# Will this change to a Trainium2 kernel pass its check?

The kernel runs 3 model parts in a row (gptneo, yuan, nllbd) on the 8 cores of one Trainium2 chip. It is written with Tile and Bass and kept as a source tree under src/, which a build step joins into one file. The check builds it, runs it in the instruction-level simulator with the race detector on, and compares the outputs with a reference. The source before the change passes.

## The change

~~~diff
--- a/src/nllbd/loads.py
+++ b/src/nllbd/loads.py
@@ -10,10 +10,11 @@
 def _whole(k, name, v, n):
     w = k.ins["nllbd_" + v].rearrange("(k p) n -> p k n", p=128)
     return [k.stream.load(name, w[:, t, :], lambda x: x[:, t, :]) for t in range(n)]
-def memory(k, after):
-    k.sp.wait(*after)
+def first(k, after):
+    return _tiled(k, ("q", "k", "v"), after)
+def memory(k):
     _whole(k, "n_mem", "mem", MEM_TILES)
-    _tiled(k, ("q", "k", "v", "ck", "cv"))
+    _tiled(k, ("ck", "cv"))
 def self_weights(k, after):
     k.sp.wait(*after)
     line = _line(k, "n_bo", "o")
--- a/src/nllbd/raw.py
+++ b/src/nllbd/raw.py
@@ -5,9 +5,10 @@
 from src.nllbd.config import TILES, TURN_BANKS, WARM_BANK
 from src.nllbd.residual import banks
 HALF = TILES // 2
-def constants(k, which, names, at, bank):
+def constants(k, which, names, at, bank, landed=()):
     nc, pe, n = k.nc, k.pe, 128 * len(names)
     out = k.bank(bank)
+    pe.wait(*landed)
     for dest, vector in (("n_gw", "nllbd_g_" + which), ("n_bw", "nllbd_b_" + which)):
         col, _ = GAINS[vector]
         for j, name in enumerate(names):
--- a/src/schedule.py
+++ b/src/schedule.py
@@ -67,16 +67,17 @@
             mixed = values.chunk(k, c, landed[c], weights)
             if c % values.HALF == values.HALF - 1:
                 values.finish(k, c // values.HALF, mixed)
+        self_weights = n_loads.first(k, (projected, scored, kept[-1]))
         y_loads.out_weights(k, mixed)
-        n_loads.memory(k, (projected, scored, kept[-1]))
-        warm.run(k, WARM_BANK, 44)
+        n_loads.memory(k)
+        raw.constants(k, "a", self_in.NAMES, 0, PRODUCT_BANK, self_weights)
+        warm.run(k, WARM_BANK, 16)
     x.gather(k.arena.peek("mix")[:], k.arena.peek("y_mt")[:].rearrange("e h t -> e (h t)"))
     with k.stage("yuan_out"):
         claim.run(k)
         out.run(k)
         residual.begin(k)
         shifted = raw.shift_by(k, [k.sb("y0")[:, c * 512:c * 512 + 512] for c in range(2)], None)
-        raw.constants(k, "a", self_in.NAMES, 0, PRODUCT_BANK)
         memory_turned = memory.turned(k)
     x.gather(k.arena.peek("y1")[:], k.arena.peek("y_ys")[:])
     with k.stage("nllbd_self"):
~~~

## Review

The diff moves raw.constants into the previous stage in src/schedule.py and splits n_loads.memory in src/nllbd/loads.py. This look reads the source around that hunk: which stages, loads, gathers and waits stand before and after the moved calls, and where are projected, scored and kept produced?

~~~text
$ cat -n src/schedule.py | sed -n '30,108p'
30	        h = g_norm.run(k, landed, spread, ident)
31	        k.table("gelu")
32	        hid, up_read = up.run(k, h, ups)
33	        key_loads = [y_loads.cache(k, "k", c, (up_read,)) for c in range(AHEAD)]
34	        y_loads.weights(k)
35	        k.table("exp")
36	        vectors.spread_late(k, late, TURN_BANKS[0])
37	        down.run(k, hid, downs)
38	    x.swap_rows(k.arena.peek("parts0")[:], k.arena.peek("g_part")[:])
39	    free, turned = {}, []
40	    with k.stage("yuan_keys"):
41	        landed = key_loads + [y_loads.cache(k, "k", c, ()) for c in range(AHEAD, CHUNKS)]
42	        for c in range(EARLY):
43	            turned.append(keys.turn_chunk(k, c, landed[c], free))
44	    with k.stage("gptneo_sum"):
45	        reduce.run(k)
46	    x.gather_rows(k.arena.peek("y0")[:], k.arena.peek("g_ys")[:])
47	    with k.stage("yuan"):
48	        for c in range(EARLY, AHEAD):
49	            turned.append(keys.turn_chunk(k, c, landed[c], free))
50	        warm.run(k, WARM_BANK, 48)
51	        tiles, root = y_norm.run(k)
52	        qk, v, projected = project.run(k, tiles, root)
53	        turned.append(keys.turn_chunk(k, AHEAD, landed[AHEAD], free))
54	        qt, new = rope.run(k, qk)
55	        k.pool.wait(projected)
56	        memory.clear(k)
57	        emptied, kept = [], []
58	        for c in range(CHUNKS):
59	            if len(turned) < CHUNKS:
60	                turned.append(keys.turn_chunk(k, len(turned), landed[len(turned)], free))
61	            scored = scores.chunk(k, c, turned[c][0], qt, emptied, kept)
62	        landed = [y_loads.cache(k, "v", c, (turned[c][1],)) for c in range(CHUNKS)]
63	        normed, diag = soften.rows(k, kept[-1], new)
64	        weights = soften.columns(k, normed)
65	        values.begin(k, v, diag)
66	        for c in range(CHUNKS):
67	            mixed = values.chunk(k, c, landed[c], weights)
68	            if c % values.HALF == values.HALF - 1:
69	                values.finish(k, c // values.HALF, mixed)
70	        y_loads.out_weights(k, mixed)
71	        n_loads.memory(k, (projected, scored, kept[-1]))
72	        warm.run(k, WARM_BANK, 44)
73	    x.gather(k.arena.peek("mix")[:], k.arena.peek("y_mt")[:].rearrange("e h t -> e (h t)"))
74	    with k.stage("yuan_out"):
75	        claim.run(k)
76	        out.run(k)
77	        residual.begin(k)
78	        shifted = raw.shift_by(k, [k.sb("y0")[:, c * 512:c * 512 + 512] for c in range(2)], None)
79	        raw.constants(k, "a", self_in.NAMES, 0, PRODUCT_BANK)
80	        memory_turned = memory.turned(k)
81	    x.gather(k.arena.peek("y1")[:], k.arena.peek("y_ys")[:])
82	    with k.stage("nllbd_self"):
83	        ready = residual.add_first(k)
84	        line = n_loads.self_weights(k, ready[:1])
85	        self_mix.mask(k)
86	        self_mix.run(k, *self_in.run(k, *raw.turned(k, "a", ready, shifted, 10)))
87	        residual.add_bias(k, "n_bo", line)
88	    x.gather(k.arena.peek("mixa")[:], k.arena.peek("n_mt")[:])
89	    with k.stage("nllbd_memory"):
90	        memory.projected(k, memory_turned)
91	        raw.constants(k, "c", ("cq",), 384, PRODUCT_BANK)
92	        warm.run(k, PRODUCT_BANK, 8)
93	    with k.stage("nllbd_cross"):
94	        come, ready = residual.add_projected(k, "mixa", "n_wo")
95	        line = n_loads.cross_weights(k, (come,))
96	        shifted = raw.shift_by(k, residual.banks(k)[:1], ready[0])
97	        cross.run(k, *raw.turned(k, "c", ready, shifted, 8))
98	        residual.add_bias(k, "n_bco", line)
99	        warm.run(k, PRODUCT_BANK, 24)
100	    nc.sync.dma_start(out=outs[0][:, :], in_=k.arena.peek("y0")[:])
101	    x.gather(k.arena.peek("mixc")[:], k.arena.peek("n_mt")[:])
102	    with k.stage("yuan_rows"):
103	        finish.yuan(k)
104	    with k.stage("nllbd_mlp"):
105	        come, ready = residual.add_projected(k, "mixc", "n_wco")
106	        w_up, w_down = n_loads.mlp_weights(k, (come,))
107	        tiles = rows.normed(k, residual.banks(k), "m", ready)
108	        mlp.down(k, mlp.up(k, tiles, w_up), w_down)
~~~

Lines 70-79 show the order before the change: out_weights, then n_loads.memory, then the gather at line 73, then raw.constants at line 79. The diff puts the q, k and v loads ahead of out_weights and raw.constants ahead of the gather. Possible hazards: PRODUCT_BANK still in use by values or warm, weight bytes overwritten early, constants destinations shared, a queue count changed. From the diff hunk: what do _tiled and _whole load, return and wait on?

~~~text
$ cat -n src/nllbd/loads.py | sed -n '1,50p'
1	from src.nllbd.config import HIDDEN, MEM_TILES, TILES
2	def shards(cols, rows, vec):
3	    out = {"nllbd_w_" + n: cols for n in ("q", "k", "v", "cq", "ck", "cv", "up")}
4	    out.update({"nllbd_b_" + n: vec for n in ("q", "k", "v", "cq", "ck", "cv", "up", "down")})
5	    return {**out, "nllbd_w_down": rows}
6	def _tiled(k, names, after=()):
7	    return [k.stream.load("n_w" + n, k.ins["nllbd_w_" + n].rearrange("(p k) n -> p k n", k=TILES), after=after) for n in names]
8	def _line(k, name, v):
9	    return k.stream.load(name, k.ins["nllbd_b_" + v].rearrange("(a n) -> a n", a=1))
10	def _whole(k, name, v, n):
11	    w = k.ins["nllbd_" + v].rearrange("(k p) n -> p k n", p=128)
12	    return [k.stream.load(name, w[:, t, :], lambda x: x[:, t, :]) for t in range(n)]
13	def memory(k, after):
14	    k.sp.wait(*after)
15	    _whole(k, "n_mem", "mem", MEM_TILES)
16	    _tiled(k, ("q", "k", "v", "ck", "cv"))
17	def self_weights(k, after):
18	    k.sp.wait(*after)
19	    line = _line(k, "n_bo", "o")
20	    _whole(k, "n_wo", "w_o", TILES)
21	    _tiled(k, ("cq",))
22	    return line
23	def cross_weights(k, after):
24	    k.sp.wait(*after)
25	    line = _line(k, "n_bco", "co")
26	    _whole(k, "n_wco", "w_co", TILES)
27	    return line
28	def mlp_weights(k, after):
29	    up = k.stream.load("n_up", k.ins["nllbd_w_up"].rearrange("(p k) n -> p k n", k=TILES), after=after)
30	    return up, _whole(k, "n_down", "w_down", HIDDEN)
~~~

The hunk at src/schedule.py line 79 calls raw.constants, whose file the diff names. This look asks which engines constants uses, which tiles it reads and writes, what it waits on, and which bank its products land in.

~~~text
$ cat -n src/nllbd/raw.py | sed -n '1,62p'
1	from src.common import evac, norm, turn, warm
2	from src.common.consts import EPS
3	from src.common.kinds import FN, OP
4	from src.common.vectors import GAINS, ROWS, gain
5	from src.nllbd.config import TILES, TURN_BANKS, WARM_BANK
6	from src.nllbd.residual import banks
7	HALF = TILES // 2
8	def constants(k, which, names, at, bank):
9	    nc, pe, n = k.nc, k.pe, 128 * len(names)
10	    out = k.bank(bank)
11	    for dest, vector in (("n_gw", "nllbd_g_" + which), ("n_bw", "nllbd_b_" + which)):
12	        col, _ = GAINS[vector]
13	        for j, name in enumerate(names):
14	            w, part = k.sb("n_w" + name), out[:, j * 128:j * 128 + 128]
15	            for t in range(TILES):
16	                v = k.sb("gains_b")[:, col + t:col + t + 1].broadcast_to([128, 128])
17	                m = nc.tensor.matmul(out=part, lhsT=v, rhs=w[:, t, :], start=j == t == 0, stop=False, skip_group_check=True)
18	            if dest == "n_bw" and name != "v":
19	                row = ROWS["nllbd_b_" + name]
20	                pick = k.sb("ident")[0:10, row:row + 1].broadcast_to([10, 128])
21	                m = nc.tensor.matmul(out=part, lhsT=pick, rhs=k.sb("bias_rows1")[:], start=False, stop=False, skip_group_check=True)
22	        p = evac.copy(k, k.dve, k.sb(dest)[:, at:at + n], out[:, 0:n], pe.mark(m))
23	        pe.wait(p)
24	def shift_by(k, rows, ready):
25	    nc, dve, stat = k.nc, k.dve, k.sb("n_shift")
26	    for i, piece in enumerate(rows):
27	        dve.wait(ready)
28	        p = dve.mark(nc.vector.bn_stats(out=stat[:, 4 + 6 * i:10 + 6 * i], in_=piece))
29	    dve.wait(p)
30	    dve.wait(dve.mark(nc.vector.bn_aggr(out=stat[:, 0:2], in_=stat[:, 4:4 + 6 * len(rows)])))
31	    return dve.mark(nc.vector.tensor_scalar(out=stat[:, 2:3], in0=stat[:, 0:1], scalar1=-1.0, scalar2=None, op0=OP.mult))
32	def turned(k, which, ready, shifted, warmth):
33	    nc, act, dve = k.nc, k.act, k.dve
34	    x, xb, h, stat, shift = banks(k), k.sb("n_xn"), k.sb("n_h"), k.sb("n_stat"), k.sb("n_shift")
35	    halves = [xb[:, 0:512], xb[:, 512:1024]]
36	    dve.wait(ready[0], shifted)
37	    first = dve.mark(nc.vector.tensor_scalar(out=halves[0], in0=x[0], scalar1=shift[:, 0:1], scalar2=None, op0=OP.subtract))
38	    act.wait(ready[1], shifted)
39	    second = act.mark(nc.scalar.activation(out=halves[1], in_=x[1], func=FN.Identity, bias=shift[:, 2:3], scale=1.0))
40	    warm.run(k, WARM_BANK, warmth)
41	    k.pe.wait(first, second)
42	    low = turn.blocks(k, TURN_BANKS[0], [xb[:, t::TILES] for t in range(HALF)])
43	    high = turn.blocks(k, TURN_BANKS[1], [xb[:, t::TILES] for t in range(HALF, TILES)])
44	    p = norm.moments(k, halves, stat, [first, second])
45	    dve.wait(p)
46	    minus = dve.mark(nc.vector.tensor_scalar(out=stat[:, 3:4], in0=stat[:, 0:1], scalar1=-1.0, scalar2=None, op0=OP.mult))
47	    g = gain(k, "nllbd_g_" + which)
48	    tiles = turn.scaled_dve(k, TURN_BANKS[0], h, g[:, 0:HALF], None, low) + turn.scaled_act(k, TURN_BANKS[1], h[:, HALF:TILES, :], g[:, HALF:TILES], None, high)
49	    return tiles, minus, norm.inverse_root(k, stat[:, 2:3], stat[:, 1:2], EPS["nllbd"], p)
50	def products(k, tiles, names, out, landed):
51	    for j, name in enumerate(names):
52	        k.pe.wait(landed)
53	        for t in range(TILES):
54	            k.pe.wait(tiles[t])
55	            m = k.nc.tensor.matmul(out=out[:, j * 128:j * 128 + 128], lhsT=k.sb("n_h")[:, t, :], rhs=k.sb("n_w" + name)[:, t, :],
56	                                   start=j == t == 0, stop=t == TILES - 1, skip_group_check=True)
57	    return k.pe.mark(m)
58	def applied(k, out, product, at, n, ready, minus, root):
59	    nc, dve, stat, t = k.nc, k.dve, k.sb("n_stat"), k.sb("n_t")[:, 0:n]
60	    dve.wait(ready, minus)
61	    p = dve.mark(nc.vector.scalar_tensor_tensor(out=t, in0=k.sb("n_gw")[:, at:at + n], scalar=stat[:, 3:4], in1=product, op0=OP.mult, op1=OP.add))
62	    dve.wait(p, root)
~~~

Raw.constants waits on PE for landed and writes n_gw and n_bw through dve; _tiled hands after to k.stream.load. Which file defines load, and where else are n_gw, n_bw, n_wq, n_wk, n_wv, n_mem and gains_b placed or mentioned?

~~~text
$ grep -rnE 'def load\(|"n_gw"|"n_bw"|"n_w[qkv]"|"n_mem"|"gains_b"|"bias_rows1"|PRODUCT_BANK|WARM_BANK *=|TURN_BANKS *=' src
src/gptneo/config.py:5:TURN_BANKS = (2, 3)
src/nllbd/self_in.py:4:from src.nllbd.config import PRODUCT_BANK, SCALE, TURN_BANKS
src/nllbd/self_in.py:8:    out = k.bank(PRODUCT_BANK)[:, 0:384]
src/nllbd/raw.py:11:    for dest, vector in (("n_gw", "nllbd_g_" + which), ("n_bw", "nllbd_b_" + which)):
src/nllbd/raw.py:16:                v = k.sb("gains_b")[:, col + t:col + t + 1].broadcast_to([128, 128])
src/nllbd/raw.py:18:            if dest == "n_bw" and name != "v":
src/nllbd/raw.py:21:                m = nc.tensor.matmul(out=part, lhsT=pick, rhs=k.sb("bias_rows1")[:], start=False, stop=False, skip_group_check=True)
src/nllbd/raw.py:61:    p = dve.mark(nc.vector.scalar_tensor_tensor(out=t, in0=k.sb("n_gw")[:, at:at + n], scalar=stat[:, 3:4], in1=product, op0=OP.mult, op1=OP.add))
src/nllbd/raw.py:63:    return dve.mark(nc.vector.scalar_tensor_tensor(out=out, in0=t, scalar=stat[:, 2:3], in1=k.sb("n_bw")[:, at:at + n], op0=OP.mult, op1=OP.add))
src/nllbd/self_mix.py:3:from src.nllbd.config import PRODUCT_BANK, SELF_BANK, SELF_MIX, SELF_TURN
src/nllbd/self_mix.py:11:    warm.run(k, PRODUCT_BANK, 10)
src/nllbd/cross.py:3:from src.nllbd.config import CROSS_BANKS, CROSS_MIX, CROSS_TURN, MEM_TILES, PRODUCT_BANK, TURN_BANKS
src/nllbd/cross.py:6:    out = k.bank(PRODUCT_BANK)[:, 0:128]
src/nllbd/cross.py:12:    warm.run(k, PRODUCT_BANK, 10)
src/nllbd/config.py:6:TURN_BANKS = (2, 3)
src/nllbd/config.py:9:PRODUCT_BANK = 6
src/nllbd/config.py:13:WARM_BANK = 7
src/nllbd/plan.py:6:    arena.plan("near", 0, ("n_mem", [128, 3, 1024], BF), ("n_memt", [128, 8, 384], BF), ("n_ck", [128, 2, 384], BF), ("n_cv", [128, 3, 2, 128], BF),
src/nllbd/plan.py:11:               ("n_gw", [128, 512], F32), ("n_bw", [128, 512], F32), ("n_t", [128, 384], F32), ("n_qkv", [128, 384], BF), ("n_bck", [128, 1], F32))
src/nllbd/memory.py:6:    mem, memt, points = k.sb("n_mem"), k.sb("n_memt"), []
src/nllbd/loads.py:15:    _whole(k, "n_mem", "mem", MEM_TILES)
src/schedule.py:6:from src.nllbd.config import PRODUCT_BANK, UP_BANKS, WARM_BANK
src/schedule.py:79:        raw.constants(k, "a", self_in.NAMES, 0, PRODUCT_BANK)
src/schedule.py:91:        raw.constants(k, "c", ("cq",), 384, PRODUCT_BANK)
src/schedule.py:92:        warm.run(k, PRODUCT_BANK, 8)
src/schedule.py:99:        warm.run(k, PRODUCT_BANK, 24)
src/common/stream.py:12:    def load(self, name, source, part=None, after=(), run=None):
src/common/vectors.py:10:    arena.plan("fixed", 2336, ("gains_b", [128, 96], BF), ("gains", [128, 96], F32), ("bias_rows0", [8, 128], BF), ("bias_rows1", [10, 128], BF),
src/common/vectors.py:14:    out = [("gains_b", cols(*GAINS[v]), k.ins[v].rearrange("(p k) -> p k", k=GAINS[v][1])) for v in names if v in GAINS]
src/common/vectors.py:36:    dve.mark(nc.vector.tensor_copy(out=k.sb("gains")[:, 0:EARLY_GAINS], in_=k.sb("gains_b")[:, 0:EARLY_GAINS]))
src/common/vectors.py:44:    p = pe.mark(nc.tensor.transpose(out=turned, in_=k.sb("bias_rows1")[:], identity=k.sb("ident")[0:10, 0:10]))
src/common/vectors.py:46:    dve.mark(nc.vector.tensor_copy(out=k.sb("gains")[:, EARLY_GAINS:96], in_=k.sb("gains_b")[:, EARLY_GAINS:96]))
src/build.py:158:def load(name):
src/yuan/config.py:12:TURN_BANKS = (6, 7)
~~~

The grep placed n_mem at src/nllbd/plan.py line 6, n_gw and n_bw at line 11, PRODUCT_BANK at 6 and load at src/common/stream.py line 12; yuan TURN_BANKS also name bank 6. What offsets do the n_ weights, n_gw and n_bw get?

~~~text
$ cat -n src/nllbd/plan.py | sed -n '1,30p'
1	from src.common.kinds import BF, F32
2	KB = 1024
3	def place(arena):
4	    arena.plan("keys", 0, *((f"n_w{n}", [128, 8, 128], BF) for n in ("q", "k", "v", "cq", "ck", "cv")), ("n_wo", [128, 8, 1024], BF),
5	               ("n_wco", [128, 8, 1024], BF), ("n_up", [128, 8, 512], BF), ("n_down", [128, 4, 1024], BF), ("n_bo", [1, 1024], BF), ("n_bco", [1, 1024], BF))
6	    arena.plan("near", 0, ("n_mem", [128, 3, 1024], BF), ("n_memt", [128, 8, 384], BF), ("n_ck", [128, 2, 384], BF), ("n_cv", [128, 3, 2, 128], BF),
7	               ("n_kp", [128, 2, 128], BF), ("n_vp", [128, 2, 128], BF))
8	    arena.plan("flow", 0, ("n_xn", [128, 1024], BF), ("n_h", [128, 8, 128], BF), ("n_q", [128, 128], BF), ("n_e", [128, 2, 384], F32), ("n_p", [128, 2, 384], BF),
9	               ("n_pt", [128, 6, 128], BF), ("n_mt", [128, 128], BF), ("n_hid", [128, 4, 128], BF), ("n_part", [128, 8, 128], BF), ("n_ys", [128, 128], BF),
10	               ("n_out0", [128, 512], BF), ("n_out1", [128, 512], BF), ("n_y1", [128, 2048], BF), ("n_stat", [128, 32], F32), ("n_shift", [128, 16], F32),
11	               ("n_gw", [128, 512], F32), ("n_bw", [128, 512], F32), ("n_t", [128, 384], F32), ("n_qkv", [128, 384], BF), ("n_bck", [128, 1], F32))
12	    arena.plan("mail", 16 * KB, ("mixa", [128, 8, 128], BF), ("mixc", [128, 8, 128], BF), ("parts1", [128, 8, 128], BF), ("y2", [128, 8, 128], BF))
~~~

The plan of src/nllbd/plan.py uses regions by name, as its line 6 showed for near. Which other tiles does the whole of src/ put into each arena region, and at which offsets?

~~~text
$ grep -rnE 'arena\.plan\(|arena\.(at|region|peek|place)|^ {15,}\("[a-z]+_?[a-z0-9_]*", \[|def plan|"(near|far|fixed)"' src
src/gptneo/plan.py:3:    arena.plan("flow", 0, ("g_up", [128, 16, 1024], BF), ("g_down", [128, 8, 2048], BF))
src/gptneo/plan.py:4:    arena.plan("work", 0, ("g_x", [128, 2048], BF), ("g_xn", [128, 2048], BF), ("g_h", [128, 16, 128], BF))
src/gptneo/plan.py:5:    arena.plan("work", 12 * 1024, ("g_stat", [128, 28], F32))
src/gptneo/plan.py:6:    arena.plan("work", 4 * 1024, ("g_part", [128, 2048], BF), ("g_hid", [128, 8, 128], BF))
src/gptneo/plan.py:7:    arena.plan("work", 12 * 1024, ("g_ys", [16, 2048], BF))
src/gptneo/plan.py:8:    arena.plan("mail", 0, ("parts0", [128, 2048], BF), ("y0", [128, 2048], BF))
src/nllbd/plan.py:4:    arena.plan("keys", 0, *((f"n_w{n}", [128, 8, 128], BF) for n in ("q", "k", "v", "cq", "ck", "cv")), ("n_wo", [128, 8, 1024], BF),
src/nllbd/plan.py:5:               ("n_wco", [128, 8, 1024], BF), ("n_up", [128, 8, 512], BF), ("n_down", [128, 4, 1024], BF), ("n_bo", [1, 1024], BF), ("n_bco", [1, 1024], BF))
src/nllbd/plan.py:6:    arena.plan("near", 0, ("n_mem", [128, 3, 1024], BF), ("n_memt", [128, 8, 384], BF), ("n_ck", [128, 2, 384], BF), ("n_cv", [128, 3, 2, 128], BF),
src/nllbd/plan.py:7:               ("n_kp", [128, 2, 128], BF), ("n_vp", [128, 2, 128], BF))
src/nllbd/plan.py:8:    arena.plan("flow", 0, ("n_xn", [128, 1024], BF), ("n_h", [128, 8, 128], BF), ("n_q", [128, 128], BF), ("n_e", [128, 2, 384], F32), ("n_p", [128, 2, 384], BF),
src/nllbd/plan.py:9:               ("n_pt", [128, 6, 128], BF), ("n_mt", [128, 128], BF), ("n_hid", [128, 4, 128], BF), ("n_part", [128, 8, 128], BF), ("n_ys", [128, 128], BF),
src/nllbd/plan.py:10:               ("n_out0", [128, 512], BF), ("n_out1", [128, 512], BF), ("n_y1", [128, 2048], BF), ("n_stat", [128, 32], F32), ("n_shift", [128, 16], F32),
src/nllbd/plan.py:11:               ("n_gw", [128, 512], F32), ("n_bw", [128, 512], F32), ("n_t", [128, 384], F32), ("n_qkv", [128, 384], BF), ("n_bck", [128, 1], F32))
src/nllbd/plan.py:12:    arena.plan("mail", 16 * KB, ("mixa", [128, 8, 128], BF), ("mixc", [128, 8, 128], BF), ("parts1", [128, 8, 128], BF), ("y2", [128, 8, 128], BF))
src/schedule.py:38:    x.swap_rows(k.arena.peek("parts0")[:], k.arena.peek("g_part")[:])
src/schedule.py:46:    x.gather_rows(k.arena.peek("y0")[:], k.arena.peek("g_ys")[:])
src/schedule.py:73:    x.gather(k.arena.peek("mix")[:], k.arena.peek("y_mt")[:].rearrange("e h t -> e (h t)"))
src/schedule.py:81:    x.gather(k.arena.peek("y1")[:], k.arena.peek("y_ys")[:])
src/schedule.py:88:    x.gather(k.arena.peek("mixa")[:], k.arena.peek("n_mt")[:])
src/schedule.py:100:    nc.sync.dma_start(out=outs[0][:, :], in_=k.arena.peek("y0")[:])
src/schedule.py:101:    x.gather(k.arena.peek("mixc")[:], k.arena.peek("n_mt")[:])
src/schedule.py:110:    nc.sync.dma_start(out=outs[1][:, :], in_=k.arena.peek("n_y1")[:])
src/schedule.py:111:    x.swap(k.arena.peek("parts1")[:], k.arena.peek("n_part")[:])
src/schedule.py:114:    x.gather(k.arena.peek("y2")[:], k.arena.peek("n_ys")[:])
src/schedule.py:118:        engine.dma_start(out=outs[2][:, c * 512:c * 512 + 512], in_=k.arena.peek(f"n_out{c}")[:])
src/common/arena.py:7:    "near": 32 * KB,
src/common/arena.py:10:    "fixed": 7 * KB,
src/common/arena.py:21:    def plan(self, region, at, *rows):
src/common/stream.py:19:        tensor = k.arena.peek(name)
src/common/stream.py:29:            t = tensors.setdefault(name, k.arena.peek(name))
src/common/consts.py:6:    arena.plan("fixed", 0, ("ident_f", [128, 128], F32), ("ident", [128, 128], BF), ("eighth", [128, 128], BF), ("fold_f", [128, 2 * SPAN], F32), ("fold", [128, 2 * SPAN], BF), ("blocks", [128, RUN], F32),
src/common/consts.py:7:               ("mask", [128, 256], BF), ("ones", [1, 128], BF), ("slots_f", [128, 16], F32), ("slots", [128, 16], BF), ("eps", [128, 2], F32), ("pad", [128, 2], F32))
src/common/vectors.py:10:    arena.plan("fixed", 2336, ("gains_b", [128, 96], BF), ("gains", [128, 96], F32), ("bias_rows0", [8, 128], BF), ("bias_rows1", [10, 128], BF),
src/common/vectors.py:11:               ("biases", [128, 18], F32), ("turn_row", [1, 128], BF), ("turn", [128, 128], F32), ("g_bd", [4, 512], BF), ("n_bd", [1, 128], BF))
src/common/exchange.py:6:            replica_groups=EVERY, shared_outs=[k.arena.peek(name)[:] for name in boxes], sems=sends))
src/common/kernel.py:23:        self.lists(point, *(self.arena.peek(n) for n in names))
src/common/kernel.py:44:            used = [self.arena.peek(n) for n in sorted(self.arena.used - self.named)] + [self.banks.banks[i] for i in sorted(self.banks.used)]
src/yuan/plan.py:5:    arena.plan("flow", 0, *((f"y_kv{c}", [128, BLOCKS, 128], BF) for c in range(CHUNKS)))
src/yuan/plan.py:6:    arena.plan("keys", 0, ("y_kt", [128, CHUNKS * BLOCKS, 128], BF))
(51 lines in all)
~~~

The grep gave src/common/stream.py line 12 as the definition of load, which the new first calls through _tiled. How does load treat after, which queue issues the transfer, and which semaphore and count does it return?

~~~text
$ cat -n src/common/stream.py | sed -n '1,45p'
1	from src.common.lane import Point
2	RING = 12
3	class Stream:
4	    def __init__(self, k):
5	        self.k = k
6	        self.sems = [k.tc.alloc_semaphore(f"load{i}") for i in range(RING)]
7	        self.groups = {}
8	        self.turn = 0
9	        self.restart()
10	    def restart(self):
11	        self.counts = [0] * RING
12	    def load(self, name, source, part=None, after=(), run=None):
13	        k, slot = self.k, self.turn % RING
14	        self.turn += 1
15	        sem = self.sems[slot]
16	        if self.counts[slot]:
17	            k.sp.wait(Point(sem, self.counts[slot], k.section))
18	        k.sp.wait(*after)
19	        tensor = k.arena.peek(name)
20	        k.nc.sync.dma_start(out=part(tensor) if part else tensor[:], in_=source, max_dma_last_dim=run).then_inc(sem, 16)
21	        self.counts[slot] += 16
22	        point = Point(sem, self.counts[slot], k.section)
23	        k.lists(point, tensor)
24	        return point
25	    def group(self, label, engine, loads):
26	        k, tensors = self.k, {}
27	        sem = self.groups[label] = k.tc.alloc_semaphore(label)
28	        for name, part, source in loads:
29	            t = tensors.setdefault(name, k.arena.peek(name))
30	            engine.dma_start(out=part(t), in_=source).then_inc(sem, 16)
31	        point = Point(sem, 16 * len(loads), k.section)
32	        k.lists(point, *tensors.values())
33	        return point
~~~

The load lines answer the queue question: load waits on sync, then counts 16 on a ring of 12. The plan grep showed y_kv chunks in flow and y_kt in keys, overlapping by region with n_gw and n_wq. Which yuan tiles share those bytes, and at which offsets?

~~~text
$ cat -n src/yuan/plan.py | sed -n '1,30p'
1	from src.common.kinds import BF, F32
2	from src.yuan.config import BLOCKS, CHUNKS, GROUPS, PACK, RUN, SPAN
3	KB = 1024
4	def place(arena):
5	    arena.plan("flow", 0, *((f"y_kv{c}", [128, BLOCKS, 128], BF) for c in range(CHUNKS)))
6	    arena.plan("keys", 0, ("y_kt", [128, CHUNKS * BLOCKS, 128], BF))
7	    arena.plan("keys", 44 * KB, ("y_pn", [128, RUN, PACK, 2, SPAN], BF))
8	    arena.plan("near", 0, *((f"y_w{n}", [128, 16, 256], BF) for n in "qkvo"))
9	    arena.plan("near", 16 * KB, ("y_blk", [128, PACK, 2, RUN, GROUPS], BF))
10	    arena.plan("work", 0, ("y_h", [128, 16, 128], BF), ("y_qk", [128, 4, 2, 64], F32), ("y_t1", [128, 4, 2, 64], F32), ("y_t2", [128, 4, 2, 64], F32),
11	               ("y_rot", [128, 4, 2, 64], BF), ("y_qt", [128, 128, 2], BF), ("y_dg", [128, 2, 128], BF), ("y_pe", [128, RUN, 2, SPAN], F32),
12	               ("y_mt", [128, 2, 128], BF), ("y_vnew", [128, 2, 128], BF), ("y_ys", [128, 256], BF))
13	    arena.plan("work", 0, ("y_high", [128, RUN, GROUPS, PACK], BF), ("y_low", [128, RUN, GROUPS, PACK], BF))
14	    arena.plan("near", 0, ("y_own0", [128, BLOCKS, PACK, 2], F32), ("y_own1", [128, BLOCKS, PACK, 2], F32), ("y_sum", [128, BLOCKS, PACK], F32))
15	    arena.plan("work", 6 * KB, ("y_sq1", [128, 1024], BF), ("y_sq2", [128, 1024], BF))
16	    arena.plan("fixed", 7 * KB - 64, ("y_stat", [128, 16], F32))
17	    arena.plan("mail", 8 * KB, ("mix", [128, 8, 256], BF), ("y1", [128, 8, 256], BF))
~~~

The diff shows values.chunk and values.finish just before the moved calls, and the listing of src/schedule.py has values.begin, scores.chunk, soften and keys.turn_chunk earlier in the same stage. Which banks and tiles does src/yuan use, and where does PE or dve touch bank 6 or the flow tiles?

~~~text
$ grep -rnE 'bank|k\.sb\(|wait\(|mark\(|^def |CHUNKS =|BLOCKS =|stream\.load|matmul|transpose' src/yuan
src/yuan/norm.py:6:def run(k):
src/yuan/norm.py:8:    x, h, stat = k.sb("y0"), k.sb("y_h"), k.sb("y_stat")
src/yuan/norm.py:11:    a = act.mark(nc.scalar.activation(out=k.sb("y_sq1")[:], in_=x[:, 0:1024], func=FN.Square, accum_out=stat[:, 0:1]))
src/yuan/norm.py:12:    p = dve.mark(nc.vector.scalar_tensor_tensor(out=k.sb("y_sq2")[:], in0=x[:, 1024:2048], scalar=1.0, in1=x[:, 1024:2048],
src/yuan/norm.py:14:    dve.wait(a, p)
src/yuan/norm.py:15:    p = dve.mark(nc.vector.tensor_tensor(out=stat[:, 3:4], in0=stat[:, 0:1], in1=stat[:, 1:2], op=OP.add))
src/yuan/config.py:2:CHUNKS = 8
src/yuan/config.py:8:BLOCKS = PER_CHUNK * RUN
src/yuan/values.py:4:def bank(k, half):
src/yuan/values.py:5:    return k.bank(MIX_BANKS[half])[:, 0:128].rearrange("e (t h) -> e t h", h=2)
src/yuan/values.py:6:def begin(k, v_ready, dg_ready):
src/yuan/values.py:7:    k.pe.wait(v_ready, dg_ready)
src/yuan/values.py:10:            k.nc.tensor.matmul(out=bank(k, half)[:, :, i], lhsT=k.sb("y_vnew")[:, i, :], rhs=k.sb("y_dg")[:, i, half * 64:half * 64 + 64],
src/yuan/values.py:12:def chunk(k, c, landed, weights):
src/yuan/values.py:13:    v, blk, out = k.sb(f"y_kv{c}"), k.sb("y_blk"), bank(k, c // HALF)
src/yuan/values.py:14:    k.pe.wait(landed, weights[c // HALF])
src/yuan/values.py:18:        m = k.nc.tensor.matmul(out=out[:, at:at + PACK, :].rearrange("e b h -> e (b h)"), lhsT=v[:, j, :],
src/yuan/values.py:21:    p = k.pe.mark(m)
src/yuan/values.py:24:def finish(k, half, ready):
src/yuan/values.py:25:    out = k.sb("y_mt")[:, :, half * 64:half * 64 + 64].rearrange("e h t -> e t h")
src/yuan/values.py:26:    p = evac.copy(k, k.dve, out, bank(k, half), ready)
src/yuan/project.py:3:def run(k, tiles, root):
src/yuan/project.py:5:    h, w = k.sb("y_h"), [k.sb("y_w" + n) for n in "qkv"]
src/yuan/project.py:6:    out = [k.bank(QK_BANK)[:, 0:256], k.bank(QK_BANK)[:, 256:512], k.bank(V_BANK)[:, 0:256]]
src/yuan/project.py:8:        pe.wait(tiles[t])
src/yuan/project.py:10:            m = nc.tensor.matmul(out=out[i], lhsT=h[:, t, :], rhs=w[i][:, t, :], start=t == 0 and i != 1, stop=t == TILES - 1, skip_group_check=True)
src/yuan/project.py:11:    done, r = pe.mark(m), k.sb("y_stat")[:, 2:3]
src/yuan/project.py:13:    act.wait(done, root)
src/yuan/project.py:14:    qk = act.mark(nc.scalar.activation(out=k.sb("y_qk")[:].rearrange("p a b c -> p (a b c)"), in_=k.bank(QK_BANK), func=FN.Copy, scale=r))
src/yuan/project.py:15:    dve.wait(done, root)
src/yuan/project.py:16:    v = dve.mark(nc.vector.tensor_scalar(out=k.sb("y_vnew")[:].rearrange("p a b -> p (a b)"), in0=out[2], scalar1=r, scalar2=None, op0=OP.mult))
src/yuan/rope.py:4:def run(k, ready):
src/yuan/rope.py:6:    qk, t1, t2, rot, stat, angle = (k.sb(n) for n in ("y_qk", "y_t1", "y_t2", "y_rot", "y_stat", "turn"))
src/yuan/rope.py:8:    dve.wait(ready)
src/yuan/rope.py:9:    dve.mark(nc.vector.tensor_tensor(out=t1[:], in0=qk[:], in1=cos, op=OP.mult))
src/yuan/rope.py:10:    dve.wait(dve.mark(nc.vector.tensor_tensor(out=t2[:], in0=qk[:], in1=sin, op=OP.mult)))
src/yuan/rope.py:11:    dve.mark(nc.vector.tensor_tensor(out=rot[:, :, 0, :], in0=t1[:, :, 0, :], in1=t2[:, :, 1, :], op=OP.subtract))
src/yuan/rope.py:12:    turned = dve.mark(nc.vector.tensor_tensor(out=rot[:, :, 1, :], in0=t1[:, :, 1, :], in1=t2[:, :, 0, :], op=OP.add))
src/yuan/rope.py:13:    k.pe.wait(turned)
src/yuan/rope.py:15:    dve.wait(q)
(105 lines in all)
~~~

The plan lines answer: y_kt lies at keys 0 under n_wq, y_kv in flow under n_gw (offset sum 20416). Open hazards: bank 6 against MIX_BANKS and turn banks; y_kt readers. Which banks and y_kt accesses, and which chunk sizes, do the src/yuan lines name?

~~~text
$ grep -rnE 'BANK|y_kt|^(RUN|PER_CHUNK|PACK|SPAN|GROUPS|HALF|AHEAD|EARLY) =|scored|y_kv|return |emptied|pe\.wait\((d|v|w|e|f|t)' src/yuan
src/yuan/norm.py:5:from src.yuan.config import TILES, TURN_BANKS
src/yuan/norm.py:9:    low = turn.blocks(k, TURN_BANKS[0], [x[:, t::TILES] for t in range(8)])
src/yuan/norm.py:10:    high = turn.blocks(k, TURN_BANKS[1], [x[:, t::TILES] for t in range(8, 16)])
src/yuan/norm.py:18:    tiles = turn.scaled_dve(k, TURN_BANKS[0], h, g[:, 0:8], None, low) + turn.scaled_act(k, TURN_BANKS[1], h[:, 8:16, :], g[:, 8:16], None, high)
src/yuan/norm.py:19:    return tiles, root
src/yuan/config.py:3:RUN = 8
src/yuan/config.py:4:PACK = RUN // 2
src/yuan/config.py:5:SPAN = 128 // RUN
src/yuan/config.py:6:GROUPS = 128 // PACK
src/yuan/config.py:7:PER_CHUNK = GROUPS // CHUNKS
src/yuan/config.py:11:KEY_BANKS = (0, 1, 2, 3)
src/yuan/config.py:12:TURN_BANKS = (6, 7)
src/yuan/config.py:13:QK_BANK, V_BANK, Q_BANK = 4, 5, 6
src/yuan/config.py:14:SCORE_BANKS = (4, 5)
src/yuan/config.py:15:FOLD_BANK, BACK_BANKS = 6, (7, 4)
src/yuan/config.py:16:MIX_BANKS = (0, 1)
src/yuan/config.py:17:OUT_BANK = 2
src/yuan/values.py:2:from src.yuan.config import BLOCKS, CHUNKS, MIX_BANKS, PACK, PER_CHUNK, RUN
src/yuan/values.py:3:HALF = CHUNKS // 2
src/yuan/values.py:5:    return k.bank(MIX_BANKS[half])[:, 0:128].rearrange("e (t h) -> e t h", h=2)
src/yuan/values.py:7:    k.pe.wait(v_ready, dg_ready)
src/yuan/values.py:13:    v, blk, out = k.sb(f"y_kv{c}"), k.sb("y_blk"), bank(k, c // HALF)
src/yuan/values.py:22:    k.ends(p, f"y_kv{c}")
src/yuan/values.py:23:    return p
src/yuan/project.py:2:from src.yuan.config import QK_BANK, TILES, V_BANK
src/yuan/project.py:6:    out = [k.bank(QK_BANK)[:, 0:256], k.bank(QK_BANK)[:, 256:512], k.bank(V_BANK)[:, 0:256]]
src/yuan/project.py:8:        pe.wait(tiles[t])
src/yuan/project.py:14:    qk = act.mark(nc.scalar.activation(out=k.sb("y_qk")[:].rearrange("p a b c -> p (a b c)"), in_=k.bank(QK_BANK), func=FN.Copy, scale=r))
src/yuan/project.py:17:    return qk, v, done
src/yuan/rope.py:3:from src.yuan.config import Q_BANK, SCALE
src/yuan/rope.py:13:    k.pe.wait(turned)
src/yuan/rope.py:14:    q = turn.blocks(k, Q_BANK, [rot[:, i].rearrange("p a b -> p (a b)") for i in range(2)])
src/yuan/rope.py:16:    pq = k.half(Q_BANK)[:, 0:256].rearrange("e (h t) -> e h t", h=2)
src/yuan/rope.py:23:    return qt, new
src/yuan/plan.py:5:    arena.plan("flow", 0, *((f"y_kv{c}", [128, BLOCKS, 128], BF) for c in range(CHUNKS)))
src/yuan/plan.py:6:    arena.plan("keys", 0, ("y_kt", [128, CHUNKS * BLOCKS, 128], BF))
src/yuan/soften.py:3:from src.yuan.config import BACK_BANKS, FOLD_BANK, GROUPS, PACK, RUN, SCALE, SPAN
src/yuan/soften.py:6:    s = k.bank(FOLD_BANK)[:, 0:256].rearrange("p (a h s) -> p a h s", a=RUN, h=2)
src/yuan/soften.py:15:    warm.run(k, BACK_BANKS[0], 12)
src/yuan/soften.py:33:    return p, d
(69 lines in all)
~~~

The plan grep pointed to src/common/kernel.py lines 23 and 44 for lists and the stage's used tiles. How does a stage gather its tiles, and may n_gw, n_bw and the n_w weights be used in the yuan stage beside y_kv and y_kt in the same bytes?

~~~text
$ cat -n src/common/kernel.py | sed -n '1,75p'
1	from contextlib import contextmanager
2	from src.common.arena import Arena
3	from src.common.banks import Banks
4	from src.common.lane import Lane
5	from src.common.stream import Stream
6	class Kernel:
7	    def __init__(self, tc, ins, outs, stack):
8	        nc = tc.nc
9	        self.tc, self.nc, self.ins, self.outs = tc, nc, ins, outs
10	        self.arena, self.banks = Arena(nc, stack), Banks(nc)
11	        self.sb, self.bank, self.half = self.arena.__getitem__, self.banks.floats, self.banks.halves
12	        self.pe, self.act = Lane(tc, "pe", nc.tensor), Lane(tc, "act", nc.scalar)
13	        self.dve, self.pool = Lane(tc, "dve", nc.vector), Lane(tc, "pool", nc.gpsimd)
14	        self.sp = Lane(tc, "sp", nc.sync)
15	        self.lanes = [self.pe, self.act, self.dve, self.pool, self.sp]
16	        self.section, self.done = 0, None
17	        self.stream = Stream(self)
18	        self.tables = {"exp": "natural_log_exp_and_others", "gelu": "gelu_apprx_tanh_and_others"}
19	    def lists(self, point, *tensors):
20	        self.done.setdefault((point.sem, point.value), []).extend(t[:] for t in tensors)
21	    def ends(self, point, *names):
22	        self.named.update(names)
23	        self.lists(point, *(self.arena.peek(n) for n in names))
24	    def set_apart(self):
25	        if (self.dve.sem, self.dve.count) in self.done:
26	            self.dve.mark(self.nc.vector.memset(self.sb("pad")[:, 0:1], 0.0))
27	        if (self.act.sem, self.act.count) in self.done:
28	            self.act.mark(self.nc.scalar.copy(out=self.sb("pad")[:, 1:2], in_=self.sb("eps")[:, 0:1]))
29	    def table(self, which):
30	        self.nc.scalar.preload_act_table_set(self.tables[which])
31	    @contextmanager
32	    def stage(self, name):
33	        self.section += 1
34	        self.done, self.named = {}, set()
35	        for lane in self.lanes:
36	            lane.restart(self.section)
37	        self.stream.restart()
38	        self.arena.used.clear()
39	        self.banks.used.clear()
40	        with self.tc.tile_critical(name=name, done=self.done):
41	            yield
42	            self.set_apart()
43	            last = [(lane.sem, lane.count) for lane in self.lanes if lane.count]
44	            used = [self.arena.peek(n) for n in sorted(self.arena.used - self.named)] + [self.banks.banks[i] for i in sorted(self.banks.used)]
45	            for key in last:
46	                self.done.setdefault(key, []).extend(t[:] for t in used)
~~~

The kernel lines answer in part: used tiles that ends has not named are listed under each lane's last point; these lines do not settle whether overlapping tiles may be used within a stage. Config shows bank 6 as FOLD_BANK, MIX_BANKS 0 and 1. Which instructions read bank 6 in soften, touch y_kt, follow out_weights, or belong to claim?

~~~text
$ grep -rnE 'claim|FOLD_BANK\)|[(=]s[][,).]|in[01]?_?=s\b|def out_weights|"y_wo"|"y_kt"|scored|def (columns|rows|finish)|pe\.wait\((done|p|e|sums|ready|exp|a)\b|memset\(' src
src/gptneo/norm.py:10:    k.pe.wait(p, ident)
src/nllbd/self_in.py:10:    k.pe.wait(p)
src/nllbd/mixing.py:18:        k.pe.wait(p)
src/nllbd/raw.py:23:        pe.wait(p)
src/nllbd/self_mix.py:9:    m = k.nc.tensor.matmul(out=s, lhsT=k.sb("n_q")[:], rhs=k.sb("n_kp")[:].rearrange("p h r -> p (h r)"), start=False, stop=True)
src/nllbd/cross.py:11:    ready = [pe.mark(nc.tensor.matmul(out=s[i], lhsT=k.sb("n_q")[:], rhs=k.sb("n_ck")[:, i, :], start=True, stop=True)) for i in range(2)]
src/nllbd/mlp.py:29:            k.pe.wait(ready[m], landed[m])
src/nllbd/claim.py:5:        p = k.dve.mark(k.nc.vector.memset(_corner(k.sb(n)), 0.0))
src/nllbd/memory.py:14:        p = k.pool.mark(k.nc.gpsimd.memset(k.sb(n)[:], 0.0))
src/schedule.py:7:from src.nllbd import claim, cross, finish, loads as n_loads, memory, mlp, plan as n_plan, raw, residual, rows, self_in, self_mix
src/schedule.py:61:            scored = scores.chunk(k, c, turned[c][0], qt, emptied, kept)
src/schedule.py:71:        n_loads.memory(k, (projected, scored, kept[-1]))
src/schedule.py:75:        claim.run(k)
src/common/soft.py:2:def rows(k, scores, e, out, stat, ready, shared=None):
src/common/turn.py:5:        t = k.nc.tensor.transpose(out=turned[:, i * 128:i * 128 + 128], in_=s, identity=k.sb("ident")[:])
src/common/consts.py:11:    p = pool.mark(nc.gpsimd.memset(ident_f[:], 0.0))
src/common/consts.py:15:    dve.mark(nc.vector.memset(k.sb("ones")[:], 1.0))
src/common/consts.py:16:    dve.mark(nc.vector.memset(k.sb("eps")[:, 0:1], 1e-5))
src/common/consts.py:17:    dve.mark(nc.vector.memset(k.sb("eps")[:, 1:2], 1e-6))
src/common/consts.py:29:    p = pool.mark(nc.gpsimd.memset(mask[:], 0.0))
src/common/kernel.py:26:            self.dve.mark(self.nc.vector.memset(self.sb("pad")[:, 0:1], 0.0))
src/build.py:123:            inner = [s for s in scopes if not isinstance(s, frozenset)] + [mine]
src/build.py:134:            inner = [s for s in scopes if not isinstance(s, frozenset)] + [mine]
src/yuan/values.py:24:def finish(k, half, ready):
src/yuan/plan.py:6:    arena.plan("keys", 0, ("y_kt", [128, CHUNKS * BLOCKS, 128], BF))
src/yuan/soften.py:4:def rows(k, kept, new):
src/yuan/soften.py:6:    s = k.bank(FOLD_BANK)[:, 0:256].rearrange("p (a h s) -> p a h s", a=RUN, h=2)
src/yuan/soften.py:12:            m = nc.tensor.matmul(out=s[:, a].rearrange("p h s -> p (h s)"), lhsT=k.sb(n)[:, a].rearrange("p n b -> p (n b)"), rhs=k.sb("fold")[:],
src/yuan/soften.py:16:    dve.wait(dve.mark(nc.vector.tensor_reduce(out=top, in_=s.rearrange("p a h s -> p h a s"), axis=AX.XY, op=OP.max)))
src/yuan/soften.py:22:        act.mark(nc.scalar.activation(out=e[:, :, i, :], in_=s[:, :, i, :], func=FN.Exp, bias=low[:, i:i + 1], scale=SCALE, accum_out=total[:, i:i + 1]))
src/yuan/soften.py:34:def columns(k, ready):
src/yuan/soften.py:36:    k.pe.wait(ready)
src/yuan/scores.py:4:    nc, dve, pool, kt, qt = k.nc, k.dve, k.pool, k.sb("y_kt"), k.sb("y_qt")
src/yuan/loads.py:6:def out_weights(k, mixed):
src/yuan/loads.py:9:        k.stream.load("y_wo", w[:, j, :], lambda t: t[:, j, :])
src/yuan/loads.py:11:    k.stream.group("heads", k.nc.scalar, [("y_wo", lambda t, j=j: t[:, j, :], w[:, j, :]) for j in range(half, TILES)])
src/yuan/out.py:4:    nc, mix, wo, out = k.nc, k.sb("mix"), k.sb("y_wo"), k.bank(OUT_BANK)[:, 0:256]
src/yuan/keys.py:6:    kv, kt = k.sb(f"y_kv{c}"), k.sb("y_kt")
src/yuan/keys.py:18:            k.ends(read, "y_kt")
~~~

The grep showed bank 6 read at soften.py lines 16 and 22, with PE waiting on ready at line 36; out_weights loads y_wo in a loop at loads.py line 9. It did not show claim's name list or the line marking scored. Those two and ring reuse stay open. Does the changed kernel pass?

## Verdict

1. The change issues the n_wq, n_wk and n_wv loads before out_weights and runs raw.constants in stage yuan, behind a new PE wait on those loads.
2. Weights: n_wq to n_wv lie at keys 0, under y_kt. The old loads came after out_weights(mixed). Now stream.py line 18 makes sync wait on projected, scored and kept[-1]. These likely cover the last y_kt read; the marking lines were not read. The landing is covered by pe.wait(*landed), which replaces the stage boundary.
3. Constants: n_gw starts at flow 2048+2048+256+3072+1536+1536+256+1024+2048+256+1024+1024+4096+128+64 = 20416 and n_bw ends at 24512, inside y_kv2 (16384 to 24576). Values.py line 18 reads y_kv on PE earlier, and dve writes only after pe.mark (raw.py line 22).
4. Bank 6: soften.py lines 16 and 22 read FOLD_BANK; PE waits at line 36, likely behind those reads. MIX_BANKS are 0 and 1.
5. Ring: later loads may reuse a slot of q, k or v, but stream.py line 17 waits for the earlier count first, so the first increment meets the PE wait. No wait cycle appears: sync needs nothing from constants.
6. Weighs most, and open: claim.py line 5 clears corners after constants now. Its list was not read; the grep for quoted n_gw did not hit it. Likely harmless.

Forecast: passes.

## The check

~~~text
tile_stack_gptneo_yuan_nllbd.py: 49 modules, 1178 lines
Relative error of output 0 in the simulator: 2.825e-03
Relative error of output 1 in the simulator: 4.173e-03
Relative error of output 2 in the simulator: 6.424e-03
1 passed
~~~

## What the pass rests on

The run answered that the changed kernel passes, with errors of 2.825e-03, 4.173e-03 and 6.424e-03. The wait on landed in raw.constants is the candidate for what carries the pass. Which lines of lib/concourse name RaceCondition or the check for conflicting and uninitialized reads?

~~~text
$ grep -rnE 'RaceCondition|potentially conflicting|uninitialized' lib/concourse
(library or docs, not printed)
~~~

Removing the wait on landed would matter only if no other wait on PE meets the three weight loads. Which further lines of src/yuan/loads.py load the v chunks and out weights, and on what do they wait?

~~~text
$ grep -rnE . src/yuan/loads.py
1:from src.yuan.config import CHUNKS, PER_CHUNK, RUN, TILES
2:def shards(cols, heads):
3:    return {"yuan_w_q": cols, "yuan_w_k": cols, "yuan_w_v": cols, "yuan_w_o": cols, "yuan_k_past": heads, "yuan_v_past": heads}
4:def weights(k):
5:    return [k.stream.load("y_w" + n, k.ins["yuan_w_" + n].rearrange("(p k) n -> p (k n)", k=TILES), lambda t: t[:].rearrange("p k n -> p (k n)"), run=1024) for n in "qkv"]
6:def out_weights(k, mixed):
7:    w, half = k.ins["yuan_w_o"].rearrange("(k e) n -> e k n", e=128), TILES // 2
8:    for j in range(half):
9:        k.stream.load("y_wo", w[:, j, :], lambda t: t[:, j, :])
10:    k.act.wait(mixed)
11:    k.stream.group("heads", k.nc.scalar, [("y_wo", lambda t, j=j: t[:, j, :], w[:, j, :]) for j in range(half, TILES)])
12:def cache(k, which, c, after):
13:    source = k.ins[f"yuan_{which}_past"].rearrange("(c n b) h (s r) e -> c (b h s) n (r e)", c=CHUNKS, n=PER_CHUNK, r=RUN)
14:    return k.stream.load(f"y_kv{c}", source[c], lambda t: t[:].rearrange("p (n r) e -> p n (r e)", r=RUN), after=after)
~~~

The trace left claim's list of names and the line that marks scored open. This look asks for the whole of src/nllbd/claim.py: which tiles does it clear, and is n_gw or n_bw among them?

~~~text
$ grep -rnE . src/nllbd/claim.py
1:ON_DVE = ("n_stat", "n_xn", "n_h", "n_q", "n_p", "n_pt", "n_mt", "n_hid", "n_part", "n_ys", "n_out0", "n_out1", "n_t", "n_qkv")
2:ON_ACT = ("n_e", "n_xn", "n_h", "n_hid", "n_part")
3:def run(k):
4:    for n in ON_DVE:
5:        p = k.dve.mark(k.nc.vector.memset(_corner(k.sb(n)), 0.0))
6:    k.act.wait(p)
7:    for n in ON_ACT:
8:        k.act.mark(k.nc.scalar.copy(out=_corner(k.sb(n)), in_=k.sb("eps")[:, 0:1]))
9:def _corner(tensor):
10:    flat = tensor[:] if len(tensor.shape) == 2 else tensor[:].rearrange("p a b -> p (a b)")
11:    return flat[:, 0:1]
~~~

The claim lines closed the open point of the trace: n_gw and n_bw are not in either list. The load lines showed mixed waited on act at line 10, not on sync. Does PE reading n_wq, n_wk and n_wv without the wait on landed fail, and under which name?

The line pe.wait(*landed) in raw.constants orders the PE matmuls that read n_wq, n_wk and n_wv after the three sync loads that write them. Both now stand in stage yuan, so no stage boundary separates them. The values waits meet the y_kv loads, which use other ring slots, and likely nothing else on PE meets the weight loads. Without the line, the matmul at raw.py line 17 of the unchanged numbering reads n_wq with no order against its DMA write, so a data race is to be reported.

~~~diff
--- a/src/nllbd/raw.py
+++ b/src/nllbd/raw.py
@@ -8,7 +8,6 @@
 def constants(k, which, names, at, bank, landed=()):
     nc, pe, n = k.nc, k.pe, 128 * len(names)
     out = k.bank(bank)
-    pe.wait(*landed)
     for dest, vector in (("n_gw", "nllbd_g_" + which), ("n_bw", "nllbd_b_" + which)):
         col, _ = GAINS[vector]
         for j, name in enumerate(names):
~~~

The build should succeed, and the run should stop with a RaceCondition between the DMA write of n_wq (or n_wk, n_wv) and the PE matmul in raw.constants that reads it.

~~~text
tile_stack_gptneo_yuan_nllbd.py: 49 modules, 1177 lines
E   concourse.bass_interp.WorkerRaceCondition: Worker process crashed during simulation: 1 (exit code 1), 2 (exit code 1), 3 (exit code 1), 4 (exit code 1), 5 (exit code 1), 6 (exit code 1), 7 (exit code 1), 8 (exit code 1)
E   Worker 1 raised bass_rust.RaceCondition: Single-core race (core 0)
E   READ(timed_kernel/n_wq_164) without proper synchronization with prior op WRITE(timed_kernel/n_wq_164) that updates load1 to 64, but this READ only waited on load1 >= 48. The prior op is SDMA packets on HWDGE queue of SP (qSPDynamicHW) engines 0,1,2,3,4,5,6,7,8,9,10,11,12,13,14,15 (#37 on engine 0).
E   Prior Instruction I-1876 :  SP DMACopy wait:S[dve]>=82 out=[dt.bfloat16@timed_kernel/n_wq_164_set:[[1024, 128], [1, 1024]]] in=[dt.bfloat16@nllbd_w_q_set:[[1024, 128], [1, 1024]]] queue=qSPDynamicHW mode=Copy oob_is_err=True cce_op=AluOpType.bypass single_packet=False ant_dge_precooked=True  update:S[load1]+=16 layer=timed_kernel
E   Current Instruction I-1913 :  PE Matmult out=[dt.float32@bank6_set:[[512, 128], [1, 128]]] in=[dt.bfloat16@timed_kernel/n_wq_164_set:[[1024, 128], [1, 128]], dt.bfloat16@timed_kernel/gains_b_108_set+48:[[96, 128], [0, 128]]] start_tensor_calc=True stop_tensor_calc=False tile_size=(128, 128) tile_position=(0, 0)  layer=timed_kernel
E   Prior WRITE AP: PhysicalAccessPattern(ap=[[1024, 128], [1, 1024]], offset=0, dtype=dt.bfloat16, dynamic_ap_info=None, memref='timed_kernel/n_wq_164', memsetref='timed_kernel/n_wq_164_set', shape_register=None, bass_ap=None)
E   Current READ AP: PhysicalAccessPattern(ap=[[1024, 128], [1, 128]], offset=0, dtype=dt.bfloat16, dynamic_ap_info=None, memref='timed_kernel/n_wq_164', memsetref='timed_kernel/n_wq_164_set', shape_register=None, bass_ap=None)
E   Shadow view of prior WRITE:373
E   Shadow view of current READ:656
E   Prior Instruction Traceback:
E     File "test_sim_stack_gptneo_yuan_nllbd.py", line 1161, in test_tile_stack_gptneo_yuan_nllbd
E       _rtest()
E     File "test_sim_stack_gptneo_yuan_nllbd.py", line 867, in test_tile_stack_gptneo_yuan_nllbd
E       _ret = tile_stack_gptneo_yuan_nllbd_kernel(tc, ins, outs)
E     File "src/main.py:9, in tile_stack_gptneo_yuan_nllbd_kernel
E       schedule__run(tc, ins, outs, stack)
E     File "src/schedule.py:70, in schedule__run
E       self_weights = nllbd_loads__first(k, (projected, scored, kept[-1]))
E     File "src/nllbd/loads.py:14, in nllbd_loads__first
E       return nllbd_loads___tiled(k, ("q", "k", "v"), after)
E     File "src/nllbd/loads.py:7, in nllbd_loads___tiled
E       return [k.stream.load("n_w" + n, k.ins["nllbd_w_" + n].rearrange("(p k) n -> p k n", k=nllbd_config__TILES), after=after) for n in names]
E     File "src/common/stream.py:20, in load
E       k.nc.sync.dma_start(out=part(tensor) if part else tensor[:], in_=source, max_dma_last_dim=run).then_inc(sem, 16)
E   Current Instruction Traceback:
E     File "test_sim_stack_gptneo_yuan_nllbd.py", line 1161, in test_tile_stack_gptneo_yuan_nllbd
E       _rtest()
E     File "test_sim_stack_gptneo_yuan_nllbd.py", line 867, in test_tile_stack_gptneo_yuan_nllbd
E       _ret = tile_stack_gptneo_yuan_nllbd_kernel(tc, ins, outs)
E     File "src/main.py:9, in tile_stack_gptneo_yuan_nllbd_kernel
E       schedule__run(tc, ins, outs, stack)
E     File "src/schedule.py:73, in schedule__run
E       nllbd_raw__constants(k, "a", nllbd_self_in__NAMES, 0, nllbd_config__PRODUCT_BANK, self_weights)
E     File "src/nllbd/raw.py:17, in nllbd_raw__constants
E       m = nc.tensor.matmul(out=part, lhsT=v, rhs=w[:, t, :], start=j == t == 0, stop=False, skip_group_check=True)
E   caused by RuntimeError: in instruction I-1913: OpDebugInfo(OpDebugInfoData { op_name: None, tensorizer_id: None, filename: Some("tile_stack_gptneo_yuan_nllbd.py"), lineno: Some(560), bass_funcname: Some("nllbd_raw__constants"), kernel_name: Some("test_tile_stack_gptneo_yuan_nllbd:timed_kernel"), 
E   (The other workers' errors are in this exception's `raised`, and on stderr.)
1 failed
~~~

## Why

In the changed kernel the loads of n_wq, n_wk and n_wv and the matmuls of constants "a" that read them stand in one stage, yuan. In src/nllbd/raw.py, pe.wait(*landed) makes PE wait for the points that stream.load returned for these tiles. With that line the check passed. Without it the run ended in a RaceCondition: the matmul at raw.py line 17 read n_wq having waited only on load1 >= 48, while the SP queue's write updates load1 to 64. The removal took all three waits at once, and the printed report names n_wq; the three were not tested singly. To carry away: in these versions constants "a" passed with its weight loads in an earlier stage, or in its own stage behind pe.wait(*landed), and raced in its own stage without that wait.

Read before the verdict: src/schedule.py:30-108, src/nllbd/loads.py:1-50, src/nllbd/raw.py:1-62, src/nllbd/plan.py:1-30, src/common/stream.py:1-45, src/yuan/plan.py:1-30, src/common/kernel.py:1-75.
